# Will this change to a Trainium2 kernel pass its check?

The kernel runs 3 model parts in a row (tinystar, lstm, stablelm) on the 8 cores of one Trainium2 chip. It is written with Tile and Bass and kept as a source tree under src/, which a build step joins into one file. The check builds it, runs it in the instruction-level simulator with the race detector on, and compares the outputs with a reference. The source before the change passes.

## The change

~~~diff
--- a/src/common/order.py
+++ b/src/common/order.py
@@ -51,8 +51,9 @@
     def arrived(self, lane, tensor):
         for dma, n in self.arrivals.get(tensor.name, ()):
             lane.wait(dma, n)
-    def load(self, lane, out, in_, *tensors, engine=None):
-        n = lane.mark((engine or self.lanes.nc.sync).dma_start(out=out, in_=in_), 16)
+    def load(self, lane, out, in_, *tensors, engine=None, run=None):
+        cap = {"max_dma_last_dim": run} if run else {}
+        n = lane.mark((engine or self.lanes.nc.sync).dma_start(out=out, in_=in_, **cap), 16)
         if tensors:
             self.done(lane, *tensors)
         return n
--- a/src/common/stream.py
+++ b/src/common/stream.py
@@ -1,7 +1,7 @@
 RING = 10
 class Load:
-    def __init__(self, tensor, *copies):
-        self.tensor, self.copies, self.names = tensor, copies, [tensor.name]
+    def __init__(self, tensor, *copies, run=None):
+        self.tensor, self.copies, self.names, self.run = tensor, copies, [tensor.name], run
     def over(self, *tensors):
         self.names += [t.name for t in tensors]
         return self
@@ -36,7 +36,7 @@
             s.sp.wait(lane, lane.n)
             s.claim(s.sp, *load.names)
             for out, in_ in load.copies:
-                s.load(lane, out, in_)
+                s.load(lane, out, in_, run=load.run)
             s.hand(lane, load.tensor)
             s.arrivals.setdefault(load.tensor.name, []).append((lane, lane.n))
             self.sent += 1
--- a/src/duet.py
+++ b/src/duet.py
@@ -40,14 +40,14 @@
     def pieces(self):
         low, high = (0, 1), (2, 3)
         return (
-            (self.pump(1), self.second_drive, self.own_inputs(0), self.by_step(2), self.by_step(3), self.drive(1, low), self.turn(1)),
-            (self.pump(1), self.own_inputs(1), self.drive(1, high), self.turn(3)),
-            (self.pump(1), self.project(0), self.first_rows, self.by_step(4), self.by_step(5), self.drive(2, low), self.turn(2)),
-            (self.pump(1), self.own_inputs(2), self.drive(2, high), self.statistics, self.by_step(6), self.by_step(7), self.turn(3)),
-            (self.pump(1), self.own_inputs(3), self.turned, self.drive(3, low), self.turn(2)),
-            (self.pump(1), self.drive(3, high), self.qkv(0)),
-            (self.pump(1), self.qkv(1), self.project(1), self.turn(1)),
-            (self.pump(1), self.qkv(2), self.project(2)),
+            (self.pump(2), self.second_drive, self.own_inputs(0), self.by_step(2), self.by_step(3), self.drive(1, low), self.turn(1)),
+            (self.pump(2), self.own_inputs(1), self.drive(1, high), self.turn(1)),
+            (self.pump(2), self.project(0), self.first_rows, self.by_step(4), self.by_step(5), self.drive(2, low), self.turn(1)),
+            (self.pump(2), self.own_inputs(2), self.drive(2, high), self.statistics, self.by_step(6), self.by_step(7), self.turn(1)),
+            (self.pump(2), self.own_inputs(3), self.turned, self.drive(3, low), self.turn(1)),
+            (self.pump(2), self.drive(3, high), self.qkv(0)),
+            (self.pump(2), self.qkv(1), self.project(1)),
+            (self.pump(2), self.qkv(2), self.project(2)),
         )
     def sends(self):
         ls, sl, gather = self.ls, self.sl, self.exchange.gather
--- a/src/schedule.py
+++ b/src/schedule.py
@@ -25,7 +25,7 @@
     w_back, w_in, h0a, h0b, c0, *rest = lstm_load.loads(ins, c, ls)
     start = [c0.over(slots[6]), *rest, w_v.over(slots[6]), h0a.over(slots[0]), w_q.over(slots[0]), h0b.over(slots[1]), w_k.over(slots[1])]
     wkv, w_q1, w_o1 = second[:3]
-    return [*first, *keys[0], *keys[1], wkv, w_q1, w_o1, *second[3:9], w_back, w_in, *keys[2], *keys[3], *second[9:], *keys[4], *start,
+    return [*first, wkv, *keys[0], w_q1, w_o1, *second[3:9], w_back, w_in, *keys[1], *keys[2], *keys[3], *second[9:], *keys[4], *start,
             *(half for pair in keys[5:] for half in pair), *values, w_o]
 def run(tc, ins, outs):
     nc = tc.nc
--- a/src/stablelm/load.py
+++ b/src/stablelm/load.py
@@ -32,7 +32,7 @@
 def cache(tensors, src, parts=1):
     n = CHUNK // parts
     view = lambda b: src[b:b + n].rearrange("b h (hi lo) e -> (h hi) b (lo e)", lo=4)
-    return [Load(t, (t[:, k * n:(k + 1) * n, :], view(CHUNK * i + k * n))) for i, t in enumerate(tensors) for k in range(parts)]
+    return [Load(t, (t[:, k * n:(k + 1) * n, :], view(CHUNK * i + k * n)), run=512) for i, t in enumerate(tensors) for k in range(parts)]
 def weights(ins, p):
     view = lambda name: ins["stablelm_w_" + name].rearrange("(k p) n -> p k n", p=P)
     return [Load(t, (t[:], view(name))) for t, name in zip((*p.w, p.w_o), "qkvo")]
--- a/src/tinystar/attend.py
+++ b/src/tinystar/attend.py
@@ -1,7 +1,7 @@
 from src.common.order import Section
 from src.common.types import P, Act, Alu, Axis
 from src.tinystar.config import E, GROUPS, JT, PER, ROWS, upper
-PASS = (0, 2, 1, 3)
+PASS = (3, 1, 2, 0)
 class Attend:
     def __init__(self, s, arena, c, p, l):
         self.s, self.nc, self.arena, self.c, self.p, self.l = s, s.lanes.nc, arena, c, p, l
@@ -155,7 +155,7 @@
                     a.invert(g - 1)
                 if j == 3 and g:
                     a.divide(g - 1)
-                if j % 2 and g + 1 < GROUPS:
+                if j % 2 == 0 and g + 1 < GROUPS:
                     a.score(4 * (g + 1) + j // 2)
                     a.top(4 * (g + 1) + j // 2)
             if g + 1 < GROUPS:
--- a/src/tinystar/layers.py
+++ b/src/tinystar/layers.py
@@ -7,12 +7,12 @@
         exchange.gather(p.kvall[l][:], p.kv[:])
         if l == 0:
             start.later(lanes, arena, c, p, ins, gap, vectors)
-        attend.run(lanes, arena, c, p, l, stream, (7, 12)[l])
+        attend.run(lanes, arena, c, p, l, stream, (7, 14)[l])
         if l == 0:
             start.second_vectors(lanes, arena, c, p)
             lanes.nc.gpsimd.memset(p.qt[E:E + 1, :, :], 0.0)
             between()
         else:
             before_last()
-        ffn.run(lanes, arena, c, p, l, keys, stream, ((1, 8), (1, 12))[l])
+        ffn.run(lanes, arena, c, p, l, keys, stream, ((1, 6), (1, 12))[l])
 
--- a/src/tinystar/project.py
+++ b/src/tinystar/project.py
@@ -59,6 +59,8 @@
         keys_values(s, arena, p, l, tiles)
         s.done(s.pe, p.xn, c.ident)
         queries(s, arena, p, l, p.slots.take(), tiles)
+        if l:
+            cached.turn(s, 1)
         s.done(s.dve, p.ht, p.rstd)
         s.done(s.act, p.ht)
 
~~~

## Review

The diff alters pump counts, turn counts, the order of stream loads, the PASS order in attend.py, the score trigger and a DMA cap. This read of src/common/order.py asks: what do claim, give, hand, done and arrived do?

~~~text
$ cat -n src/common/order.py | sed -n '1,80p'
1	class Lane:
2	    def __init__(self, engine, sem):
3	        self.engine, self.sem, self.n, self.seen = engine, sem, 0, {}
4	    def mark(self, inst, by=1):
5	        inst.then_inc(self.sem, by)
6	        self.n += by
7	        return self.n
8	    def wait(self, other, n):
9	        if n > self.seen.get(other, 0):
10	            self.engine.wait_ge(other.sem, n)
11	            self.seen[other] = n
12	    def wait_self(self):
13	        self.wait(self, self.n)
14	class Lanes:
15	    def __init__(self, tc):
16	        nc = tc.nc
17	        self.tc, self.nc = tc, nc
18	        self.pe = Lane(nc.tensor, tc.alloc_semaphore("lane_pe"))
19	        self.act = Lane(nc.scalar, tc.alloc_semaphore("lane_act"))
20	        self.dve = Lane(nc.vector, tc.alloc_semaphore("lane_dve"))
21	        self.pool = Lane(nc.gpsimd, tc.alloc_semaphore("lane_pool"))
22	        self.sp = Lane(nc.sync, None)
23	        self.dmas = []
24	    def dma(self, name):
25	        lane = Lane(None, self.tc.alloc_semaphore(name))
26	        self.dmas.append(lane)
27	        return lane
28	class Section:
29	    def __init__(self, lanes, name):
30	        self.lanes, self.name, self.keys, self.credits, self.arrivals = lanes, name, {}, {}, {}
31	        self.ends, self.hands = {}, []
32	        self.pe, self.act, self.dve, self.pool, self.sp = lanes.pe, lanes.act, lanes.dve, lanes.pool, lanes.sp
33	    def _all(self):
34	        return [self.pe, self.act, self.dve, self.pool, self.sp, *self.lanes.dmas]
35	    def __enter__(self):
36	        for lane in self._all():
37	            lane.n, lane.seen = 0, {}
38	        self.guard = self.lanes.tc.tile_critical(name=self.name, done=self.keys)
39	        self.guard.__enter__()
40	        return self
41	    def done(self, lane, *tensors):
42	        self.ends.setdefault(lane, {}).update((t.name, t) for t in tensors)
43	    def hand(self, lane, *tensors, skip=0):
44	        self.hands.append((lane, lane.n + skip, tensors))
45	    def give(self, what, lane, n=None):
46	        self.credits.setdefault(what, []).append((lane, lane.n if n is None else n))
47	    def claim(self, lane, *what):
48	        for one in what:
49	            for other, n in self.credits.pop(one, ()):
50	                lane.wait(other, n)
51	    def arrived(self, lane, tensor):
52	        for dma, n in self.arrivals.get(tensor.name, ()):
53	            lane.wait(dma, n)
54	    def load(self, lane, out, in_, *tensors, engine=None):
55	        n = lane.mark((engine or self.lanes.nc.sync).dma_start(out=out, in_=in_), 16)
56	        if tensors:
57	            self.done(lane, *tensors)
58	        return n
59	    def __exit__(self, *args):
60	        if args[0] is None:
61	            for lane, n, tensors in self.hands:
62	                self.keys.setdefault((lane.sem, min(n, lane.n)), []).extend(t[:] for t in tensors)
63	            for lane in self._all():
64	                if lane.n:
65	                    self.keys.setdefault((lane.sem, lane.n), []).extend(t[:] for t in self.ends.get(lane, {}).values())
66	        return self.guard.__exit__(*args)
~~~

A claim waits on credits given earlier in program order, and pops them; a claim placed before a give does not wait for that give. This read of src/schedule.py asks: which list does the stream hold, and in which order do loads stand?

~~~text
$ cat -n src/schedule.py | sed -n '1,80p'
1	from src.common.arena import Arena
2	from src.common.consts import Consts
3	from src.common.exchange import Exchange
4	from src.common.order import Lanes, Section
5	from src.common.stream import Stream
6	from src.duet import Duet
7	from src.outputs import PARTS, Outputs
8	from src.lstm import load as lstm_load
9	from src.lstm.config import STEPS
10	from src.lstm.plan import Plan as LstmPlan
11	from src.stablelm import load as stablelm_load
12	from src.stablelm.keys import Keys
13	from src.stablelm.plan import Plan as StablelmPlan
14	from src.tinystar import layers as tinystar
15	from src.tinystar import load as tinystar_load
16	from src.tinystar.plan import Plan as TinystarPlan
17	SENDS = 2 + STEPS + STEPS + 1 + PARTS + STEPS // 2 + 2 + 1
18	def all_loads(ins, c, ts, ls, sl):
19	    first, second = tinystar_load.loads(ins, ts, 0), tinystar_load.loads(ins, ts, 1)
20	    halves = stablelm_load.cache(sl.keys, ins["stablelm_k_past"], 2)
21	    keys = [halves[i:i + 2] for i in range(0, len(halves), 2)]
22	    values = stablelm_load.cache(sl.values, ins["stablelm_v_past"], 2)
23	    w_q, w_k, w_v, w_o = stablelm_load.weights(ins, sl)
24	    slots = ts.slots.tensors
25	    w_back, w_in, h0a, h0b, c0, *rest = lstm_load.loads(ins, c, ls)
26	    start = [c0.over(slots[6]), *rest, w_v.over(slots[6]), h0a.over(slots[0]), w_q.over(slots[0]), h0b.over(slots[1]), w_k.over(slots[1])]
27	    wkv, w_q1, w_o1 = second[:3]
28	    return [*first, *keys[0], *keys[1], wkv, w_q1, w_o1, *second[3:9], w_back, w_in, *keys[2], *keys[3], *second[9:], *keys[4], *start,
29	            *(half for pair in keys[5:] for half in pair), *values, w_o]
30	def run(tc, ins, outs):
31	    nc = tc.nc
32	    arena, lanes = Arena(nc), Lanes(tc)
33	    ts, ls, sl = TinystarPlan(arena), LstmPlan(arena), StablelmPlan(arena)
34	    outputs = Outputs(nc, outs)
35	    c = Consts(lanes, arena)
36	    stream = Stream(lanes)
37	    stream.add(all_loads(ins, c, ts, ls, sl))
38	    keys = Keys(lanes, arena, c, sl)
39	    buffers = [*(t[:] for t in (*ts.kvall, *ls.xt, *ls.state, sl.x, *sl.mixall, sl.y2all)), *outputs.buffers()]
40	    vectors = lanes.dma("sl_vectors")
41	    with Exchange(tc, SENDS, buffers) as exchange:
42	        def between():
43	            with Section(lanes, "sl_small") as s:
44	                stablelm_load.small(s, ins, sl, vectors)
45	        def before_last():
46	            with Section(lanes, "sl_columns") as s:
47	                stablelm_load.columns(s, arena, c, sl, 4)
48	        tinystar.run(lanes, arena, c, ts, stream, exchange, ins, between, before_last, keys)
49	        Duet(lanes, arena, c, ls, sl, keys, stream, exchange).run(ts.x, outputs)
50	    nc.sync.dma_start(out=outs[2][:, :], in_=sl.y2all[:].rearrange("b r n -> b (r n)"))
~~~

all_loads lists the stream, with wkv now ahead of keys; the count is open. How many loads does src/tinystar/load.py define?

~~~text
$ cat -n src/tinystar/load.py | sed -n '1,60p'
1	import concourse.bass as bass
2	from src.common.stream import Load
3	from src.common.types import P, Alu
4	from src.tinystar.config import B_A, B_KV, B_M, B_Q, B_UP, D, E, G_A, G_M, HEADS, KT, SCALE
5	def first(s, ins, c, p, lane):
6	    view = ins["tinystar_x"].rearrange("(i c) d -> i c d", c=8)[:, bass.ds(c.pid, 1), :]
7	    return s.load(lane, p.xn[:], view.rearrange("i c d -> i (c d)"), p.xn)
8	def key_value_weights(ins, p, l):
9	    view = lambda name: ins[name][l, :, :].rearrange("(p k) n -> p k n", k=KT)
10	    return Load(p.wkv[l], (p.wkv[l][:, :, 0:E], view("tinystar_w_k")), (p.wkv[l][:, :, E:P], view("tinystar_w_v")))
11	def vectors(s, ins, p, l, lane):
12	    load = lambda out, in_: s.load(lane, out, in_, engine=None if l else s.lanes.nc.scalar)
13	    for at, name in ((G_A, "g_a"), (B_A, "b_a"), (G_M, "g_m"), (B_M, "b_m")):
14	        load(p.vec16[l][:, at:at + KT], ins["tinystar_" + name][l, :].rearrange("(p k) -> p k", k=KT))
15	    load(p.vec16[l][:, B_UP:B_Q].rearrange("p (b k) -> p b k", k=KT), ins["tinystar_b_up"][l, :].rearrange("(b p k) -> p b k", p=P, k=KT))
16	    heads = ins["tinystar_b_q"][l, :].rearrange("(h e) -> h e", e=E)
17	    for h, name in enumerate(("b_k", "b_v")):
18	        cols = slice(h * E, (h + 1) * E)
19	        load(p.vrows[l][0:HEADS, cols], heads)
20	        load(p.vrows[l][HEADS:HEADS + 1, cols], ins["tinystar_" + name][l:l + 1, :])
21	    for h, name in enumerate(("b_o", "b_down")):
22	        load(p.rows[l][0:1, h * D:(h + 1) * D], ins["tinystar_" + name][l:l + 1, :])
23	    s.done(lane, p.vrows[l], p.rows[l], p.vec16[l])
24	def vector_columns(s, arena, c, p, l, bank, lane):
25	    nc = s.lanes.nc
26	    n = HEADS + 1
27	    ps = arena.bank16(bank)[:, 0:n]
28	    s.pe.wait(lane, lane.n)
29	    k = s.pe.mark(nc.tensor.transpose(ps, p.vrows[l][:], c.ident[0:n, 0:n]))
30	    s.done(s.pe, p.vrows[l])
31	    s.dve.wait(lane, lane.n)
32	    s.dve.mark(nc.vector.tensor_copy(p.vec[l][:, 0:B_Q], p.vec16[l][:]))
33	    s.dve.wait(s.pe, k)
34	    s.dve.mark(nc.vector.tensor_scalar(p.vec[l][:, B_Q:B_KV], ps[:, 0:HEADS], SCALE, None, Alu.mult))
35	    s.dve.mark(nc.vector.tensor_copy(p.vec[l][:, B_KV:B_KV + 1], ps[:, HEADS:n]))
36	    s.done(s.dve, p.vec[l], p.vec16[l])
37	def blocks(ins, p, l):
38	    view = lambda name: ins[name][l, :, :].rearrange("(p k) n -> p k n", k=KT)
39	    up = view("tinystar_w_up")
40	    down = ins["tinystar_w_down"][l, :, :].rearrange("(b p k) n -> b p k n", p=P, k=KT)
41	    w_o = ins["tinystar_w_o"][l, :, :].rearrange("(u k e) n -> u e k n", u=2, e=E)
42	    loads = [p.slots.load(view("tinystar_w_q")), p.slots.halves(w_o[0], w_o[1])]
43	    return loads + [p.slots.load(up[:, :, b * D:(b + 1) * D]) for b in range(4)] + [p.slots.load(down[b]) for b in range(4)]
44	def loads(ins, p, l):
45	    return [key_value_weights(ins, p, l), *blocks(ins, p, l)]
~~~

This read of src/tinystar/attend.py asks: how does PASS set the use of PSUM, of the score buffers and of the running maxima?

~~~text
$ cat -n src/tinystar/attend.py | sed -n '1,80p'
1	from src.common.order import Section
2	from src.common.types import P, Act, Alu, Axis
3	from src.tinystar.config import E, GROUPS, JT, PER, ROWS, upper
4	PASS = (0, 2, 1, 3)
5	class Attend:
6	    def __init__(self, s, arena, c, p, l):
7	        self.s, self.nc, self.arena, self.c, self.p, self.l = s, s.lanes.nc, arena, c, p, l
8	        self.scored, self.topped, self.based, self.turned, self.weighed, self.mixed = ({} for _ in range(6))
9	        self.rowed, self.inverted, self.ended = {}, {}, {}
10	        self.order = [(g, m) for g in range(GROUPS) for m in PASS]
11	        self.chunks = []
12	    def keys(self):
13	        s, nc, p, kvall = self.s, self.nc, self.p, self.p.kvall[self.l]
14	        by_tile = lambda rows: kvall[rows].rearrange("p r (j i) -> p j r i", i=16)
15	        out = lambda t, rows, j: t[rows, j:j + 4, :].rearrange("p j (r i) -> p j r i", i=16)
16	        low, high = slice(0, E), slice(E, P)
17	        for t, rows in ((p.kt, low), (p.vrow, high)):
18	            for j in (0, 4):
19	                n = s.act.mark(nc.scalar.copy(out(t, rows, j), by_tile(rows)[:, j:j + 4]))
20	            if t is p.kt:
21	                self.keyed = n
22	        s.done(s.act, p.kt, p.vrow, kvall)
23	        s.pe.wait(s.act, n)
24	        ps = self.arena.bank16(7)
25	        for j in range(JT):
26	            last = nc.tensor.transpose(ps[:, j * E:(j + 1) * E], p.vrow[high, j, :], self.c.ident[high, high])
27	        n = s.pe.mark(last)
28	        s.act.wait(s.pe, n)
29	        self.valued = s.act.mark(nc.scalar.copy(p.vt[:], ps[:, 0:JT * E].rearrange("p (j e) -> p j e", e=E)))
30	    def score(self, n):
31	        s, nc, p, (g, m) = self.s, self.nc, self.p, self.order[n]
32	        if n >= 2:
33	            s.pe.wait(s.dve, self.topped[n - 2])
34	        lhs = p.qt[:, g, m * P:(m + 1) * P]
35	        keys = p.kvall[self.l][:].rearrange("p r (j i) -> p j r i", i=16)
36	        nj = 2 * m + 2
37	        for b in range(0, nj, 4):
38	            tiles, last = min(4, nj - b), b + 4 >= nj
39	            out = self.arena.bank(b // 4 if m > 1 else 2)
40	            nc.tensor.matmul(out[:, 0:tiles * P], lhsT=lhs, rhs=keys[:, b:b + tiles], start=True, stop=not last)
41	        self.scored[n] = s.pe.mark(nc.tensor.matmul(out[:, (tiles - 2) * P:tiles * P], lhsT=self.c.ident[:], rhs=p.mask[:], start=False, stop=True))
42	    def top(self, n):
43	        s, (g, m) = self.s, self.order[n]
44	        s.dve.wait(s.pe, self.scored[n])
45	        ps = self.arena.bank(0, 2) if m > 1 else self.arena.bank(2)
46	        col = self.p.top[:, 4 * g + m:4 * g + m + 1]
47	        self.topped[n] = s.dve.mark(self.nc.vector.reduce_max(col, ps[:, 0:(2 * m + 2) * P], axis=Axis.X, negate=True))
48	    def chunk(self):
49	        n = len(self.chunks)
50	        if n >= 2:
51	            self.s.pe.wait(*self.chunks[n - 2])
52	        return self.arena.bank(4 + n % 2)
53	    def base(self, g):
54	        s, nc, p = self.s, self.nc, self.p
55	        ps = self.chunk()[E:E + 1, :]
56	        s.pe.wait(s.dve, self.topped[4 * g + 3])
57	        for m in range(4):
58	            last = nc.tensor.matmul(ps[:, m * P:(m + 1) * P], lhsT=p.top[:, 4 * g + m:4 * g + m + 1], rhs=self.c.ident[:], start=m == 0,
59	                                    stop=m == 3, skip_group_check=True)
60	        n = s.pe.mark(last)
61	        s.dve.wait(s.pe, n)
62	        self.based[g] = s.dve.mark(nc.vector.tensor_copy(p.qt[E:E + 1, g, :], ps))
63	        self.chunks.append((s.dve, self.based[g]))
64	    def turn(self, g, j):
65	        s, nc, p = self.s, self.nc, self.p
66	        first = j // 2 * P
67	        ps = self.chunk()[:, 0:512 - first]
68	        s.pe.wait(s.act, self.keyed)
69	        s.pe.wait(s.dve, self.based[g])
70	        nc.tensor.matmul(ps, lhsT=p.kt[:, j, :], rhs=p.qt[:, g, first:], start=True, stop=False)
71	        mask = p.maskt[:, j % 2].rearrange("p m n -> p (m n)")[:, 0:512 - first]
72	        self.turned[g, j] = s.pe.mark(nc.tensor.matmul(ps, lhsT=self.c.ident[:], rhs=mask, start=False, stop=True))
73	        self.chunks.append(None)
74	    def weigh(self, g, j):
75	        s, p, n = self.s, self.p, 8 * g + j
76	        bank = 4 + (len(self.chunks) - 1) % 2
77	        s.act.wait(s.pe, self.turned[g, j])
78	        if n >= 4:
79	            s.act.wait(s.pe, self.mixed[divmod(n - 4, 8)])
80	        cols = 512 - j // 2 * P
~~~

This read of the rest of src/tinystar/attend.py asks: in which order do run and its loop issue score, top, invert, divide and the pumps?

~~~text
$ cat -n src/tinystar/attend.py | sed -n '81,160p'
81	        self.weighed[g, j] = s.act.mark(self.nc.scalar.activation(p.pt[n % 4][:, 0:cols], self.arena.bank(bank)[:, 0:cols], Act.Exp))
82	        self.chunks[-1] = (s.act, self.weighed[g, j])
83	    def mix(self, g, j):
84	        s, nc, p, n = self.s, self.nc, self.p, 8 * g + j
85	        s.pe.wait(s.act, self.weighed[g, j])
86	        if j == 0:
87	            s.pe.wait(s.act, self.valued)
88	            if g >= 2:
89	                s.pe.wait(s.dve, self.ended[g - 2])
90	            if g:
91	                s.pe.wait(s.dve, self.inverted[g - 1])
92	        first, weights = j // 2, p.pt[n % 4]
93	        out = self.arena.bank(6 + g % 2)[0:E, first * P:]
94	        nc.tensor.matmul(out, lhsT=p.vt[:, j, :], rhs=weights[:, 0:512 - first * P], start=j == 0, stop=j == JT - 1, skip_group_check=True)
95	        for m in range(first, 4):
96	            last = nc.tensor.matmul(self.arena.bank(3)[:, m:m + 1], lhsT=weights[:, (m - first) * P:(m - first + 1) * P], rhs=p.ones[:, 0:1],
97	                                    start=j == 0 and m == 0, stop=j == JT - 1, skip_group_check=True)
98	        self.mixed[g, j] = s.pe.mark(last)
99	    def invert(self, g):
100	        s, nc, p = self.s, self.nc, self.p
101	        s.dve.wait(s.pe, self.mixed[g, JT - 1])
102	        self.inverted[g] = s.dve.mark(nc.vector.reciprocal(p.inv[:], self.arena.bank(3)[:, 0:4]))
103	        if g:
104	            s.dve.wait(s.pe, self.rowed[g - 1])
105	        s.dve.wait_self()
106	        for m in range(4):
107	            n = s.dve.mark(nc.vector.tensor_scalar(p.diag[:, m, :], self.c.ident[:], p.inv[:, m:m + 1], None, Alu.mult))
108	        self.diagonal = n
109	    def divide(self, g):
110	        s, nc, p = self.s, self.nc, self.p
111	        ps = self.arena.bank(6 + g % 2)
112	        s.pe.wait(s.dve, self.diagonal)
113	        for m in range(4):
114	            last = nc.tensor.matmul(ps[E:P, m * P:(m + 1) * P], lhsT=p.ones[:], rhs=p.diag[:, m, :], start=m == 0, stop=m == 3, skip_group_check=True)
115	        self.rowed[g] = s.pe.mark(last)
116	        s.act.wait(s.pe, self.rowed[g])
117	        if g:
118	            s.act.wait(s.dve, self.ended[g - 1])
119	        s.dve.wait(s.act, s.act.mark(nc.scalar.copy(p.wide[:], ps[E:P, :])))
120	        view = lambda t: t.rearrange("p (m h i) -> p h m i", h=PER, i=ROWS)
121	        heads = [upper(4 * g + h) for h in range(PER)]
122	        for u in sorted({u for u, _ in heads}):
123	            h0, n = [u for u, _ in heads].index(u), sum(v == u for v, _ in heads)
124	            k = heads[h0][1]
125	            for i in range(n):
126	                out = p.mix[u * E:(u + 1) * E, k + i, :].rearrange("p (m i) -> p m i", i=ROWS)
127	                s.dve.mark(nc.vector.tensor_tensor(out, view(ps[0:E, :])[:, h0 + i], view(p.wide[:])[:, h0 + i], Alu.mult))
128	        self.ended[g] = s.dve.n
129	    def finish(self):
130	        s, p, (b01, b23, b45, b67) = self.s, self.p, self.arena.pairs
131	        s.done(s.pe, p.qt, p.kt, p.kvall[self.l], p.vrow, p.vt, p.top, p.mask, p.maskt, self.c.ident, *p.pt, b01, b23, b45, b67)
132	        s.done(s.pe, p.ones, p.diag)
133	        s.done(s.act, p.vt, p.wide, *p.pt, b45, b67)
134	        s.done(s.dve, p.qt, p.mix, p.top, p.inv, p.diag, p.wide, b01, b23, b45, b67)
135	def run(lanes, arena, c, p, l, stream, loads):
136	    with Section(lanes, f"attend{l}") as s:
137	        a = Attend(s, arena, c, p, l)
138	        a.score(0)
139	        s.sp.wait(s.pe, a.scored[0])
140	        stream.pump(s, loads)
141	        a.top(0)
142	        for n in range(1, 4):
143	            a.score(n)
144	            a.top(n)
145	            if n == 1:
146	                a.keys()
147	        a.base(0)
148	        for g in range(GROUPS):
149	            for j in range(JT):
150	                a.turn(g, j)
151	                a.weigh(g, j)
152	                if j:
153	                    a.mix(g, j - 1)
154	                if j == 0 and g:
155	                    a.invert(g - 1)
156	                if j == 3 and g:
157	                    a.divide(g - 1)
158	                if j % 2 and g + 1 < GROUPS:
159	                    a.score(4 * (g + 1) + j // 2)
160	                    a.top(4 * (g + 1) + j // 2)
~~~

This read of src/tinystar/project.py asks: where does the added cached.turn(s, 1) stand, and which PSUM does the projection hold at that point?

~~~text
$ cat -n src/tinystar/project.py | sed -n '1,80p'
1	from src.common import norm
2	from src.common.order import Section
3	from src.common.types import P, Act, Alu
4	from src.tinystar.config import B_A, B_KV, B_Q, D, E, G_A, HALF, HEADS, KT, PER, ROWS, SCALE
5	def normed(s, arena, c, p, l, gain, bias):
6	    vec = p.vec[l]
7	    ready = norm.centre(s, p.xn[:, 0:HALF], p.x[0][:], p)
8	    ready = norm.centre(s, p.xn[:, HALF:D], p.x[1][:], p)
9	    tiles = []
10	    for h, lane in enumerate((s.dve, s.act)):
11	        ps = arena.bank16(6 + h)
12	        n = norm.turn(s, c, 6 + h, ps, [p.xn[:, k::KT] for k in range(3 * h, 3 * h + 3)], ready)
13	        lane.wait(s.pe, n)
14	        for i in range(3):
15	            k = 3 * h + i
16	            out = norm.scale(s, lane, p.ht[:, k, :], ps[:, i * P:(i + 1) * P], vec[:, gain + k:gain + k + 1], vec[:, bias + k:bias + k + 1])
17	            tiles.append((lane, out))
18	    return tiles
19	def chain(s, out, weights, p, tiles):
20	    for k in range(KT):
21	        s.pe.wait(*tiles[k])
22	        last = s.lanes.nc.tensor.matmul(out, lhsT=weights(k), rhs=p.ht[:, k, :], start=k == 0, stop=k == KT - 1)
23	    return s.pe.mark(last)
24	def keys_values(s, arena, p, l, tiles):
25	    out = arena.bank(0)[:, 0:P]
26	    n = chain(s, out, lambda k: p.wkv[l][:, k, :], p, tiles)
27	    s.dve.wait(s.pe, n)
28	    s.dve.mark(s.lanes.nc.vector.tensor_scalar(p.kv[:], out, p.vec[l][:, B_KV:B_KV + 1], None, Alu.add))
29	    s.hand(s.dve, p.kv)
30	    s.done(s.dve, arena.pairs[0])
31	    s.done(s.pe, p.wkv[l], arena.pairs[0])
32	def queries(s, arena, p, l, w, tiles):
33	    nc = s.lanes.nc
34	    for n in range(HEADS // 2):
35	        out = arena.bank(2 + n)[:, 0:P]
36	        s.claim(s.pe, 2 + n)
37	        ready = chain(s, out, lambda k: w[:, k, n * P:(n + 1) * P], p, tiles)
38	        for half, lane in enumerate((s.act, s.dve)):
39	            h, rows = 2 * n + half, slice(half * E, (half + 1) * E)
40	            dst = p.qt[0:E, h // PER, :].rearrange("p (m h i) -> p m h i", h=PER, i=ROWS)[:, :, h % PER, :]
41	            src, bias = out[rows].rearrange("p (m i) -> p m i", i=ROWS), p.vec[l][rows, B_Q + h:B_Q + h + 1]
42	            lane.wait(s.pe, ready)
43	            if half:
44	                lane.mark(nc.vector.tensor_scalar(dst, src, SCALE, bias, Alu.mult, Alu.add))
45	            else:
46	                lane.mark(nc.scalar.activation(dst, src, Act.Identity, bias=bias, scale=SCALE))
47	            s.done(lane, arena.pairs[1 + n // 2])
48	    p.slots.free(s, w)
49	    s.done(s.pe, p.ht, *arena.pairs[1:])
50	    s.done(s.dve, p.qt, p.vec[l])
51	    s.done(s.act, p.qt, p.vec[l])
52	def run(lanes, arena, c, p, l, cached):
53	    norm.power(lanes, c, p)
54	    with Section(lanes, f"project{l}") as s:
55	        if l:
56	            cached.turn(s, 3, (s.act,))
57	        tiles = normed(s, arena, c, p, l, G_A, B_A)
58	        s.done(s.dve, p.mv, p.xn, *p.x)
59	        keys_values(s, arena, p, l, tiles)
60	        s.done(s.pe, p.xn, c.ident)
61	        queries(s, arena, p, l, p.slots.take(), tiles)
62	        s.done(s.dve, p.ht, p.rstd)
63	        s.done(s.act, p.ht)
~~~

This read of src/stablelm/keys.py asks: what does turn read and write, on which PSUM banks and engines, and what does it give, claim and await?

~~~text
$ cat -n src/stablelm/keys.py | sed -n '1,80p'
1	from src.common.types import P
2	from src.stablelm.config import CHUNK
3	BLOCK = 4
4	class Keys:
5	    def __init__(self, lanes, arena, c, p):
6	        self.nc, self.arena, self.c, self.p = lanes.nc, arena, c, p
7	        self.next, self.section, self.copied = 0, None, {}
8	    def turn(self, s, n, lanes=None):
9	        if self.section is not s:
10	            self.section, self.copied = s, {}
11	        nc, lanes = self.nc, lanes or (s.dve, s.act)
12	        for q in range(self.next, self.next + n):
13	            at, ps = q * BLOCK % CHUNK, self.arena.bank16(4 + q % 2)
14	            tensor = self.p.keys[q * BLOCK // CHUNK]
15	            block = tensor[:, at:at + BLOCK, :].rearrange("p b n -> p (b n)")
16	            lane = lanes[q % len(lanes)]
17	            s.arrived(s.pe, tensor)
18	            s.claim(s.pe, 4 + q % 2)
19	            if q - 2 in self.copied:
20	                s.pe.wait(*self.copied[q - 2])
21	            for i in range(8):
22	                last = nc.tensor.transpose(ps[:, i * P:(i + 1) * P], block[:, i * P:(i + 1) * P], self.c.ident[:])
23	            k = s.pe.mark(last)
24	            lane.wait(s.pe, k)
25	            self.copied[q] = (lane, lane.mark((nc.scalar.copy if lane is s.act else nc.vector.tensor_copy)(block, ps)))
26	            s.give(4 + q % 2, *self.copied[q])
27	            s.done(s.pe, tensor, self.c.ident, self.arena.pairs[2])
28	            s.done(lane, tensor, self.arena.pairs[2])
29	        self.next += n
~~~

The lines showed claims and credits local to a Section, turn on banks 4 and 5, and the alternating score banks. The hazards are turn reading an unloaded key tile, and bank 4 or 5 against queries. This grep over src asks: where are CHUNK, pump and turn set or called?

~~~text
$ grep -rnE 'CHUNK\b|\.pump\(|\.turn\(|[^a-z]turn\(|finish\(|keys\.next|BATCH|PAST' src
src/duet.py:10:    def turn(self, n):
src/duet.py:11:        return lambda s: self.keys.turn(s, n)
src/duet.py:13:        return lambda s: self.stream.pump(s, n)
src/duet.py:43:            (self.pump(1), self.second_drive, self.own_inputs(0), self.by_step(2), self.by_step(3), self.drive(1, low), self.turn(1)),
src/duet.py:44:            (self.pump(1), self.own_inputs(1), self.drive(1, high), self.turn(3)),
src/duet.py:45:            (self.pump(1), self.project(0), self.first_rows, self.by_step(4), self.by_step(5), self.drive(2, low), self.turn(2)),
src/duet.py:46:            (self.pump(1), self.own_inputs(2), self.drive(2, high), self.statistics, self.by_step(6), self.by_step(7), self.turn(3)),
src/duet.py:47:            (self.pump(1), self.own_inputs(3), self.turned, self.drive(3, low), self.turn(2)),
src/duet.py:48:            (self.pump(1), self.drive(3, high), self.qkv(0)),
src/duet.py:49:            (self.pump(1), self.qkv(1), self.project(1), self.turn(1)),
src/duet.py:50:            (self.pump(1), self.qkv(2), self.project(2)),
src/duet.py:65:            self.keys.turn(s, 5)
src/duet.py:71:            self.stream.pump(s, len(self.stream.loads) - self.stream.sent)
src/duet.py:72:            self.keys.turn(s, 32 - self.keys.next)
src/duet.py:95:                d.finish(half)
src/tinystar/start.py:39:        stream.pump(s, 2)
src/tinystar/project.py:12:        n = norm.turn(s, c, 6 + h, ps, [p.xn[:, k::KT] for k in range(3 * h, 3 * h + 3)], ready)
src/tinystar/project.py:56:            cached.turn(s, 3, (s.act,))
src/tinystar/ffn.py:50:        stream.pump(s, loads[0])
src/tinystar/ffn.py:57:            cached.turn(s, 3, (s.act,))
src/tinystar/ffn.py:64:        stream.pump(s, loads[1])
src/tinystar/attend.py:64:    def turn(self, g, j):
src/tinystar/attend.py:129:    def finish(self):
src/tinystar/attend.py:140:        stream.pump(s, loads)
src/tinystar/attend.py:150:                a.turn(g, j)
src/tinystar/attend.py:166:        a.finish()
src/common/norm.py:17:def turn(s, c, bank, ps, tiles, ready):
src/stablelm/config.py:1:BATCH, D, HEADS, E, PAST = 128, 2048, 4, 64, 128
src/stablelm/config.py:7:CHUNK = 16
src/stablelm/plan.py:2:from src.stablelm.config import BATCH, CHUNK, GROUPS, HALF, HEADS, KT, OWN, PER, ROT, RUN
src/stablelm/plan.py:19:        self.keys = [keys.take(f"sl_k{i}", [P, CHUNK, RUN], BF16) for i in range(BATCH // CHUNK)]
src/stablelm/plan.py:20:        self.values = [arena.region(name, skip=skip).take(f"sl_v{i}", [P, CHUNK, RUN], BF16) for i, (name, skip) in enumerate(VALUES)]
src/stablelm/plan.py:32:        self.qx = early.take("sl_qx", [P, 8, BATCH], BF16)
src/stablelm/attend.py:2:from src.stablelm.config import CHUNK, E, GROUPS, HEADS, OWN, PER, SCALE
src/stablelm/attend.py:17:            keys = p.keys[b // CHUNK]
src/stablelm/attend.py:20:                last = nc.tensor.matmul(ps[:, at:at + 8], lhsT=keys[:, b % CHUNK, pair * P:(pair + 1) * P], rhs=p.qx[:, :, b],
src/stablelm/attend.py:78:            values, at = p.values[b // CHUNK], b % PER * 8
src/stablelm/attend.py:81:                last = nc.tensor.matmul(ps[:, at:at + 8], lhsT=values[:, b % CHUNK, pair * P:(pair + 1) * P], rhs=p.px[g][:, pair, :, b % PER],
src/stablelm/attend.py:99:    def finish(self, half):
src/stablelm/load.py:4:from src.stablelm.config import BATCH, CHUNK, E, GROUPS, KT, OWN, PER
(49 lines in all)
~~~

CHUNK is 16, four blocks per key tile, so project1 turns 0 to 3 stay in keys[0]. This read of src/common/arena.py asks: do bank(5) and bank16(5) name the same PSUM bytes?

~~~text
$ cat -n src/common/arena.py | sed -n '1,60p'
1	from src.common.types import BF16, F32, P, U8
2	KB = 1024
3	SIZES = {F32: 4, BF16: 2, U8: 1}
4	REGIONS = {
5	    "const": (0, 17 * KB),
6	    "act": (17 * KB, 47616),
7	    "ring": (17 * KB + 47616, 63 * KB),
8	    "raw": (80 * KB + 47616, 16 * KB),
9	    "keys": (96 * KB + 47616, 64 * KB),
10	}
11	END = 160 * KB + 47616
12	class Region:
13	    def __init__(self, arena, name, start, size):
14	        self.arena, self.name, self.at, self.end = arena, name, start, start + size
15	    def take(self, name, shape, dtype):
16	        size = SIZES[dtype]
17	        for n in shape[1:]:
18	            size *= n
19	        at = self.at
20	        self.at += -(-size // 32) * 32
21	        assert self.at <= self.end, f"{name} ends {self.at - self.end} bytes behind region {self.name}"
22	        return self.arena.place(name, shape, dtype, at)
23	class Arena:
24	    def __init__(self, nc):
25	        self.nc = nc
26	        self.base = -(-nc.sbuf_base // 32) * 32
27	        self.slab = nc.alloc_sbuf_tensor("arena", [P, END + 32], U8)
28	        self.pairs = [nc.alloc_psum_tensor(f"banks{2 * i}{2 * i + 1}", [P, 1024], F32) for i in range(4)]
29	    def place(self, name, shape, dtype, at):
30	        return self.nc.alloc_sbuf_tensor_at(name, list(shape), dtype, offset=self.base + at)
31	    def region(self, name, skip=0):
32	        start, size = REGIONS[name]
33	        return Region(self, name, start + skip, size - skip)
34	    def bank(self, i, n=1):
35	        first = i % 2 * 512
36	        return self.pairs[i // 2][:, first:first + 512 * n]
37	    def bank16(self, i, n=1):
38	        return self.bank(i, n).bitcast(BF16)
~~~

This read of src/tinystar/config.py asks: what are HEADS, E, KT and GROUPS?

~~~text
$ cat -n src/tinystar/config.py | sed -n '1,30p'
1	LAYERS = 2
2	TOKENS, D, HEADS, E, FFN = 1024, 768, 12, 64, 3072
3	KT = D // 128
4	EPS = 1e-5
5	SCALE = 0.125
6	NEG = -1e30
7	JT = 8
8	HALF = D // 2
9	GROUPS, PER = 3, 4
10	ROWS = 32
11	G_A, B_A, G_M, B_M, B_UP, B_Q, B_KV = 0, 6, 12, 18, 24, 48, 60
12	VECTORS = 61
13	def upper(h):
14	    return h // 6, h % 6
~~~

queries writes bank 5 for n=3 and gives no bank credit; the added turn takes q=3, again bank 5, and its claim and copied[1] look spent. The DMA cap is still open. This grep asks: what do the docs say of the race detector's rule and of max_dma_last_dim?

~~~text
$ grep -rnE '[Rr]ace detect|happens.before|vector clock|max_dma_last_dim|data race' docs
(library or docs, not printed)
~~~

The grep pointed to docs/trainium-docs/memories/02-psum.md lines 189 and 206 on unordered bank use. This read asks: does the detector judge by wait order, whatever the bytes?

~~~text
$ cat -n docs/trainium-docs/memories/02-psum.md | sed -n '180,215p'
(library or docs, not printed)
~~~

Line 206 of that page ties the detector to the use of one bank and quadrant by two engines that nothing orders, whatever the bytes. The effect of run=512 stays open. The hazard that the read lines should make fire is bank 5 in project1: queries n=3 against turn q=3. Does the check report that as a race?

## Verdict

1. The change moves loads, pumps and turns, reverses PASS, scores earlier, caps cache DMAs and adds cached.turn(s, 1) after queries in project1.
2. Attend: PASS (3, 1, 2, 0) still alternates banks 0-1 with bank 2; score waits on topped[n-2] (attend.py 32-33). Scores at j = 0, 2, 4, 6 each wait on marks issued earlier. This looks closed.
3. Stream: before attend1, 2+7+1+6 = 16 loads are sent; after it 16+14 = 30, as before with 18+12. keys[0] arrives in ffn0; blocks 0 to 3 lie in it (CHUNK 16, BLOCK 4). keys[1] arrives in attend1, before ffn1 turns blocks 4 to 6.
4. Bank 5: turn(3) uses banks 4, 5, 4. queries n=3 claims and pops the credit of bank 5 (project.py 36), writes it, then ACT and DVE read it (38-46), with no give. The added block q=3 uses bank 4+1 = 5: claim finds nothing, copied[1] was already waited for, arrivals are empty in this Section. PE transposes into bank 5 without waiting for those reads. Formerly the Section ended there.
5. The detector judges two engines by their order per bank and quadrant (02-psum.md 206), so this likely fires as a data race. The DMA cap's unit remains open, weighed as minor.

Forecast: data race.

## The check

~~~text
tile_stack_tinystar_lstm_stablelm.py: 33 modules, 1515 lines
E   concourse.bass_interp.WorkerRaceCondition: Worker process crashed during simulation: 1 (exit code 1), 2 (exit code 1), 3 (exit code 1), 4 (exit code 1), 5 (exit code 1), 6 (exit code 1), 7 (exit code 1), 8 (exit code 1)
E   Worker 1 raised bass_rust.PsumBankConflict: PSUM bank conflict (core 0): PE WRITE(banks45) and the earlier Activation READ(banks45) both use PSUM bank 5, partitions 0-31, and nothing orders them: the earlier instruction is Activation instruction #91 and engine PE is only synchronized with Activation instructions through #87. Two engines may not access one 2048-byte PSUM bank within the same 32-partition quadrant at the same time, reads included and whether or not their bytes overlap (here partitions 0-63 on Activation and 0-127 on PE): the bank is one single-ported RAM per partition and the hardware does not arbitrate. On trn2 the NEFF runs to completion and NRT reports TRAINIUM_NC_ERROR_TYPE_PSUM_COLLISION (NRT_EXEC_COMPLETED_WITH_ERR, code 1004), a colliding read can return corrupted data and a colliding Activation or DVE write is mostly dropped; measured for every pairing of a PE write, an Activation read or write and a DVE read or write in one block, clean across quadrants and across banks. Order the two with a semaphore wait, or put them on different banks. (neuron-cc's sche
E   Prior Instruction I-1284 : ACT Activation wait:S[lane_pe]>=103 out=[dt.bfloat16@timed_kernel/ts_qt_102_set+576:[[1536, 64], [128, 4], [1, 32]]] in=[dt.float32@banks45_set+512:[[1024, 64], [1, 128]], dt.float32@timed_kernel/ts_vec1_130_set+54:[[61, 64], [1, 1]], 0.125, 0] func=ActivationFunctionType.Identity  update:S[lane_act]++1 layer=timed_kernel
E   Current Instruction I-1307 :  PE Matmult out=[dt.bfloat16@banks45_set+1024:[[2048, 128], [1, 128]]] in=[dt.bfloat16@timed_kernel/ident_237_set:[[128, 128], [1, 128]], dt.bfloat16@timed_kernel/sl_k0_191_set+3072:[[4096, 128], [1, 128]]] start_tensor_calc=True stop_tensor_calc=True is_transpose=True tile_size=(128, 128) tile_position=(0, 0)  layer=timed_kernel
E   Prior READ AP: PhysicalAccessPattern(ap=[[1024, 64], [1, 128]], offset=512, dtype=dt.float32, dynamic_ap_info=None, memref='banks45', memsetref='banks45_set', shape_register=None, bass_ap=None)
E   Current WRITE AP: PhysicalAccessPattern(ap=[[2048, 128], [1, 128]], offset=1024, dtype=dt.bfloat16, dynamic_ap_info=None, memref='banks45', memsetref='banks45_set', shape_register=None, bass_ap=None)
E   Prior Instruction Traceback:
E     File "test_sim_stack_tinystar_lstm_stablelm.py", line 1161, in test_tile_stack_tinystar_lstm_stablelm
E       _rtest()
E     File "test_sim_stack_tinystar_lstm_stablelm.py", line 867, in test_tile_stack_tinystar_lstm_stablelm
E       _ret = tile_stack_tinystar_lstm_stablelm_kernel(tc, ins, outs)
E     File "src/main.py:9, in tile_stack_tinystar_lstm_stablelm_kernel
E       schedule__run(tc, ins, outs)
E     File "src/schedule.py:48, in schedule__run
E       tinystar_layers__run(lanes, arena, c, ts, stream, exchange, ins, between, before_last, keys)
E     File "src/tinystar/layers.py:6, in tinystar_layers__run
E       tinystar_project__run(lanes, arena, c, p, l, keys)
E     File "src/tinystar/project.py:61, in tinystar_project__run
E       tinystar_project__queries(s, arena, p, l, p.slots.take(), tiles)
E     File "src/tinystar/project.py:46, in tinystar_project__queries
E       lane.mark(nc.scalar.activation(dst, src, common_types__Act.Identity, bias=bias, scale=tinystar_config__SCALE))
E   Current Instruction Traceback:
E     File "test_sim_stack_tinystar_lstm_stablelm.py", line 1161, in test_tile_stack_tinystar_lstm_stablelm
E       _rtest()
E     File "test_sim_stack_tinystar_lstm_stablelm.py", line 867, in test_tile_stack_tinystar_lstm_stablelm
E       _ret = tile_stack_tinystar_lstm_stablelm_kernel(tc, ins, outs)
E     File "src/main.py:9, in tile_stack_tinystar_lstm_stablelm_kernel
E       schedule__run(tc, ins, outs)
E     File "src/schedule.py:48, in schedule__run
E       tinystar_layers__run(lanes, arena, c, ts, stream, exchange, ins, between, before_last, keys)
E     File "src/tinystar/layers.py:6, in tinystar_layers__run
E       tinystar_project__run(lanes, arena, c, p, l, keys)
E     File "src/tinystar/project.py:63, in tinystar_project__run
E       cached.turn(s, 1)
E     File "src/stablelm/keys.py:22, in turn
E       last = nc.tensor.transpose(ps[:, i * common_types__P:(i + 1) * common_types__P], block[:, i * common_types__P:(i + 1) * common_types__P], self.c.ident[:])
E   (The other workers' errors are in this exception's `raised`, and on stderr.)
1 failed
~~~

## Finding the cause

The run raised PsumBankConflict on bank 5: the ACT read of project.py line 46 against the PE transpose of keys.py line 22, as the trace had it. The DMA cap was open until now, and this message does not reach it. Does a credit from both readers in queries order the added turn?

The message names PE WRITE(banks45) from keys.py line 22 and the earlier ACT read from project.py line 46, both on bank 5; PE is synchronized with ACT through #87 but the read is #91. In project1 queries at n=3 claims bank 5, pops the credit that block 1 gave, and lets ACT and DVE read bank 5 without giving a new credit. The added line cached.turn(s, 1) then turns block 3, also on bank 4 + 3 % 2 = 5. Its claim finds nothing, and copied[1] is older than those reads, so PE adds no wait. Before the change the turn in this Section came ahead of queries. The try lets both readers give the bank back.

~~~diff
--- a/src/tinystar/project.py
+++ b/src/tinystar/project.py
@@ -45,6 +45,7 @@
             else:
                 lane.mark(nc.scalar.activation(dst, src, Act.Identity, bias=bias, scale=SCALE))
             s.done(lane, arena.pairs[1 + n // 2])
+            s.give(2 + n, lane)
     p.slots.free(s, w)
     s.done(s.pe, p.ht, *arena.pairs[1:])
     s.done(s.dve, p.qt, p.vec[l])
~~~

The claim of bank 5 by block 3 now waits for the ACT and DVE reads of queries n=3, so this conflict should be gone. The whole check likely passes; the remaining doubt is the cap of 512 on the cache DMAs, whose unit was not seen.

~~~text
tile_stack_tinystar_lstm_stablelm.py: 33 modules, 1516 lines
Relative error of output 0 in the simulator: 4.693e-03
Relative error of output 1 in the simulator: 4.977e-03
Relative error of output 2 in the simulator: 6.113e-03
1 passed
~~~

## Why

In src/tinystar/project.py the change puts cached.turn(s, 1) behind queries in the Section project1. At n=3 queries pops block 1's credit for bank 5 (tile banks45), and ACT and DVE then read that bank without giving a new one. Block 3 also takes bank 5; its claim finds nothing, and copied[1] is older than those reads. The run raised PsumBankConflict between the ACT read and the PE transpose: PE was synchronized with ACT through #87, and the read was #91. With s.give(2 + n, lane) added for both readers and the rest kept, the check passed. The message names the ACT read; no run isolates the DVE read. Within project1, PE's reuse of bank 5 held where its claim found credits from that Section's preceding readers, and failed where they had given none.

Read before the verdict: src/common/order.py:1-80, src/schedule.py:1-80, src/tinystar/load.py:1-60, src/tinystar/attend.py:1-80, src/tinystar/attend.py:81-160, src/tinystar/project.py:1-80, src/stablelm/keys.py:1-80, src/common/arena.py:1-60, src/tinystar/config.py:1-30, docs/trainium-docs/memories/02-psum.md:180-215.
